# Will this change to a Trainium2 kernel pass its check?

The kernel runs 3 model parts in a row (commandr, nemotron, minicpmd) on the 8 cores of one Trainium2 chip. It is written with Tile and Bass and kept as a source tree under src/, which a build step joins into one file. The check builds it, runs it in the instruction-level simulator with the race detector on, and compares the outputs with a reference. The source before the change passes.

## The change

~~~diff
--- a/src/common/stream.py
+++ b/src/common/stream.py
@@ -51,14 +51,14 @@
             _, a, b = src.shape
             step = max(1, PIECE // (2 * b))
             pieces += [(view[:, i : min(a, i + step), :], src[:, i : min(a, i + step), :]) for i in range(0, a, step)]
-        for i, (view, src) in enumerate(pieces):
-            self._start(f"load_{key}_{i}".replace(".", "_"), tile, view, src)
-    def _start(self, name, tile, view, src):
-        tc, sem, made = self.pg.tc, self.sems[len(self.sections) % SEMS], self.sections
-        with tc.tile_critical(name=name, done={(sem, 16): [tile]}) as section:
-            self.pg.nc.sync.dma_start(out=view, in_=src).then_inc(sem, 16)
-        if len(made) >= self.depth:
-            tc.add_manual_dep(section, made[-self.depth].name, AFTER, reason="pieces in flight")
+        tc, nc, made, sem = self.pg.tc, self.pg.nc, self.sections, self.sems[len(self.sections) % SEMS]
+        with tc.tile_critical(name=f"load_{key}".replace(".", "_"), done={(sem, 16 * len(pieces)): [tile]}) as section:
+            for i, (view, src) in enumerate(pieces):
+                if i >= self.depth:
+                    nc.sync.wait_ge(sem, 16 * (i - self.depth + 1))
+                nc.sync.dma_start(out=view, in_=src).then_inc(sem, 16)
+        if len(made) > 1:
+            tc.add_manual_dep(section, made[-2].name, AFTER, reason="loads in flight")
         if self.gate is not None:
             tc.add_manual_dep(section, self.gate.ins.name, AFTER, reason="loads keep clear of an exchange")
         made.append(section)
~~~

## Review

The change replaces one critical section per piece by one section per load in src/common/stream.py. What do depth, sems, SEMS, gate and sections hold, and how does the class use them?

~~~text
$ cat -n src/common/stream.py | sed -n '1,75p'
1	from concourse import mybir
2	from src.common.base import BF, P
3	SEMS = 16
4	PIECE = 4096
5	AFTER = mybir.DependencyInfo(mybir.DependencyClass.Sync, mybir.DependencyReason.DATA)
6	class Stream:
7	    def __init__(self, pg, size, depth):
8	        self.pg, self.size, self.depth = pg, size, depth
9	        self.sems = [pg.tc.alloc_semaphore(f"stream{i}") for i in range(SEMS)]
10	        self.queue, self.open, self.head = [], [], 0
11	        self.views, self.freed, self.sections, self.gate = {}, set(), [], None
12	    def add(self, loads):
13	        self.queue += loads
14	    def pace(self, depth):
15	        self.depth = depth
16	    def hold(self, wait):
17	        self.gate = wait
18	    def _fits(self, size):
19	        if not self.open:
20	            return 0
21	        tail = self.open[0][1]
22	        if self.head > tail:
23	            if self.head + size <= self.size:
24	                return self.head
25	            return 0 if size <= tail else None
26	        return self.head if self.head + size <= tail else None
27	    def pump(self):
28	        while self.queue:
29	            key, parts, *name = self.queue[0]
30	            size = -(-sum(2 * v.shape[1] * v.shape[2] for v in parts) // 32) * 32
31	            if name:
32	                slot = self.pg.sb(name[0], [P, size // 2])
33	            else:
34	                at = self._fits(size)
35	                if at is None:
36	                    return
37	                self.open.append((key, at, at + size))
38	                self.head = at + size
39	                slot = self.pg.arena.at("ring", at, [P, size // 2], BF, "w")
40	            self.queue.pop(0)
41	            views, first = [], 0
42	            for src in parts:
43	                p, a, b = src.shape
44	                views.append(slot[0:p, first : first + a * b].rearrange("p (a b) -> p a b", b=b))
45	                first += a * b
46	            self.fill(key, slot, list(zip(views, parts)))
47	            self.views[key] = views
48	    def fill(self, key, tile, copies):
49	        pieces = []
50	        for view, src in copies:
51	            _, a, b = src.shape
52	            step = max(1, PIECE // (2 * b))
53	            pieces += [(view[:, i : min(a, i + step), :], src[:, i : min(a, i + step), :]) for i in range(0, a, step)]
54	        for i, (view, src) in enumerate(pieces):
55	            self._start(f"load_{key}_{i}".replace(".", "_"), tile, view, src)
56	    def _start(self, name, tile, view, src):
57	        tc, sem, made = self.pg.tc, self.sems[len(self.sections) % SEMS], self.sections
58	        with tc.tile_critical(name=name, done={(sem, 16): [tile]}) as section:
59	            self.pg.nc.sync.dma_start(out=view, in_=src).then_inc(sem, 16)
60	        if len(made) >= self.depth:
61	            tc.add_manual_dep(section, made[-self.depth].name, AFTER, reason="pieces in flight")
62	        if self.gate is not None:
63	            tc.add_manual_dep(section, self.gate.ins.name, AFTER, reason="loads keep clear of an exchange")
64	        made.append(section)
65	    def ready(self, key):
66	        return key in self.views
67	    def take(self, key):
68	        self.pump()
69	        self.pg.spare.until(lambda: self.ready(key))
70	        return self.views[key]
71	    def done(self, key):
72	        self.freed.add(key)
73	        while self.open and self.open[0][0] in self.freed:
74	            self.open.pop(0)
75	        self.pump()
~~~

Lines 57-64 show one semaphore from the 16 per piece, expected at 16, and a dependency on the section depth places back. Hazards now open: the in-section wait_ge may be met by increments of different transfers in flight; the reused semaphore may keep an old count; pieces of one load and its neighbours may lose order or block the queue. Where are Stream, pace, hold, fill and wait_ge used in src?

~~~text
$ grep -rnE 'Stream\(|\.pace\(|\.hold\(|\.fill\(|\.sections|wait_ge|tile_critical|clear_sem|sem_clear' src
src/nemotron/layer.py:15:    pg.spare.fill(gaps[0])
src/nemotron/layer.py:17:    pg.spare.fill(gaps[1])
src/nemotron/layer.py:20:    pg.stream.hold(wait)
src/nemotron/layer.py:21:    pg.spare.fill(gaps[2])
src/nemotron/layer.py:33:        pg.spare.fill(2000)
src/nemotron/layer.py:38:    pg.stream.pace(4)
src/nemotron/layer.py:43:    pg.stream.pace(1)
src/nemotron/layer.py:50:    pg.stream.pace(4)
src/nemotron/layer.py:57:    pg.stream.pace(1)
src/schedule.py:50:        pg.stream = Stream(pg, plan.RING, plan.DEPTH)
src/commandr/norm.py:11:            pg.stream.fill(f"c.x{t}_{i}", x, [(x[:].unsqueeze(1), src.unsqueeze(1))])
src/common/stream.py:11:        self.views, self.freed, self.sections, self.gate = {}, set(), [], None
src/common/stream.py:46:            self.fill(key, slot, list(zip(views, parts)))
src/common/stream.py:57:        tc, sem, made = self.pg.tc, self.sems[len(self.sections) % SEMS], self.sections
src/common/stream.py:58:        with tc.tile_critical(name=name, done={(sem, 16): [tile]}) as section:
src/minicpmd/mix.py:14:    pg.stream.hold(meeting.gather((mixT[:], own[:], "R p f -> S p R f", {})))
src/minicpmd/mix.py:15:    pg.spare.fill(5000)
src/minicpmd/mix.py:25:    pg.stream.hold(meeting.gather((every[:], own[:], "R p f -> S p R f", {})))
src/minicpmd/mix.py:26:    pg.spare.fill(5000)
src/minicpmd/query.py:34:    pg.stream.hold(meeting.scatter((got[:], send[:], "R p S x -> S p R x", {})))
src/minicpmd/query.py:35:    pg.spare.fill(5000)
src/minicpmd/layer.py:11:    pg.spare.fill(6000)
src/minicpmd/layer.py:12:    pg.stream.hold(meeting.gather((y[:], first, "R i n -> S (R i) n", {})))
src/minicpmd/layer.py:21:    pg.stream.pace(3)
src/minicpmd/layer.py:24:    pg.stream.pace(1)
src/minicpmd/attention.py:66:        pg.spare.fill(3000)
~~~

Which pages of docs describe tile_critical, its done counts, waits inside it, and semaphore races?

~~~text
$ grep -rnE 'tile_critical|semaphore race|done=|in flight' docs
(library or docs, not printed)
~~~

The first grep showed depths 4, 3 and 1 through pace, and plan.DEPTH in src/schedule.py line 50. The docs grep showed 02-tile.md lines 118-172: done counts start at the section's entry. What exactly are the rules for raw waits there, on a shared semaphore?

~~~text
$ cat -n docs/trainium-docs/programming-models/02-tile.md | sed -n '116,178p'
(library or docs, not printed)
~~~

The docs grep pointed to 05-dma-engines.md line 152, on two transfers in flight on one semaphore. What does the passage say about an intermediate threshold, and does order within one queue alter it?

~~~text
$ cat -n docs/trainium-docs/engines/05-dma-engines.md | sed -n '140,170p'
(library or docs, not printed)
~~~

For a semaphore listed in done=, 02-tile.md says that values count from entry and that an increment awaits the previous section's count; 05-dma-engines.md says that, when two transfers in flight share one semaphore, a wait for the earlier one's count can pass early. The count hazard needs depth above 1 with more pieces than depth in one load. Which values do DEPTH, RING and PIECE take in src?

~~~text
$ grep -rnE 'DEPTH|RING|PIECE|stream\.add|nc\.sync\.' src
src/schedule.py:50:        pg.stream = Stream(pg, plan.RING, plan.DEPTH)
src/schedule.py:51:        pg.stream.add(plan.loads(ins))
src/common/stream.py:4:PIECE = 4096
src/common/stream.py:52:            step = max(1, PIECE // (2 * b))
src/common/stream.py:59:            self.pg.nc.sync.dma_start(out=view, in_=src).then_inc(sem, 16)
src/common/store.py:13:    pg.nc.sync.dma_start(out=out[lo:hi, :], in_=full[lo:hi, :], cond=pg.pid == 0)
src/minicpmd/layer.py:13:    nc.sync.dma_start(out=pg.outs[1][0:B, :], in_=y[:], cond=pg.pid == 0)
src/minicpmd/ffn.py:48:        nc.sync.dma_start(out=dst, in_=every[4 * g : 4 * g + 4], cond=pg.pid == 0)
src/plan.py:5:RING = 104 * 1024
src/plan.py:6:DEPTH = 4
src/plan.py:9:    "ring": (RING, *ALL),
~~~

src/plan.py line 6 sets DEPTH = 4. It is also open how large the loads are. Where does src define the functions named loads and the parts handed to the stream?

~~~text
$ grep -rnE 'def loads|loads \+=|loads\.append|loads\(' src
src/nemotron/plan.py:39:def loads(ins):
src/schedule.py:51:        pg.stream.add(plan.loads(ins))
src/commandr/plan.py:28:def loads(ins):
src/minicpmd/plan.py:67:def loads(ins):
src/plan.py:39:def loads(ins):
src/plan.py:40:    first, second = commandr.loads(ins), nemotron.loads(ins)
src/plan.py:42:    return first[:cut] + second[:1] + first[cut:] + second[1:2] + minicpmd.early(ins) + second[2:] + minicpmd.loads(ins)
~~~

src/plan.py line 42 orders the loads of commandr, nemotron and minicpmd. How large are commandr's loads, which run first with DEPTH 4?

~~~text
$ cat -n src/commandr/plan.py | sed -n '1,60p'
1	from src.common.base import P
2	from src.common.stream import k_tiles
3	from src.commandr.config import CHUNK, CHUNKS, FF, FT, HEADS, KT, TILES
4	BUFFERS = {
5	    "c_x": (4096, "c_norm", "c_norm", 6),
6	    "c_xh": (8192, "c_norm", "c_norm", 3),
7	    "c_stats": (192, "c_norm", "c_norm", 2),
8	    "c_small": (8, "c_norm", "c_norm", 24),
9	    "c_hT": (24576, "c_norm", "c_ffn"),
10	    "c_rows": (384, "c_norm", "c_norm", 2),
11	    "c_twice": (768, "c_norm", "c_norm", 2),
12	    "c_cos": (768, "c_norm", "c_ffn"),
13	    "c_sin": (768, "c_norm", "c_ffn"),
14	    "pair_swap": (256, "c_norm", "c_ffn"),
15	    "c_raw": (4608, "c_qkv", "c_ffn"),
16	    "c_qk": (3840, "c_ffn", "c_ffn"),
17	    "c_v": (768, "c_ffn", "c_ffn"),
18	    "c_glu_t": (1536, "c_ffn", "c_ffn", 2),
19	    "c_glu_a": (1536, "c_ffn", "c_ffn", 2),
20	    "c_mixT": (3072, "c_ffn", "n_qkv"),
21	    "c_hidT": (5376, "c_ffn", "n_qkv"),
22	    "c_part": (2048, "c_out", "n_qkv", 5),
23	    "c_xr": (2048, "c_ffn", "n_qkv", 4),
24	    "y0": (1024, "c_out", "end", 3),
25	}
26	BANKS = {"c_flip": (6, 7), "c_qkv": (0, 1, 2, 3, 4, 5), "c_ff": (6, 7, 0), "out_acc": (2, 3, 4, 5, 6, 7)}
27	GROUP = 8
28	def loads(ins):
29	    q, k, v, o, gate, up, down = (ins[f"commandr_w_{n}"] for n in ("q", "k", "v", "o", "gate", "up", "down"))
30	    out = []
31	    for k0 in range(0, KT, GROUP):
32	        out.append((f"c.qkv{k0 // GROUP}", [k_tiles(q, k0, k0 + GROUP, 0, P * HEADS), k_tiles(k, k0, k0 + GROUP, 0, P), k_tiles(v, k0, k0 + GROUP, 0, P)]))
33	    for j in range(0, FT, 2):
34	        cols = (P * j, min(FF, P * (j + 2)))
35	        out += [(f"c.{n}{j // 2}", [k_tiles(w, 0, KT, *cols)]) for n, w in (("gate", gate), ("up", up))]
36	    x = ins["commandr_x"]
37	    for c in range(CHUNKS):
38	        cols = (CHUNK * c, CHUNK * (c + 1))
39	        out.append((f"c.out{c}", [k_tiles(o, 0, HEADS, *cols), k_tiles(down, 0, FT, *cols)]))
40	        out += [(f"c.x{c}{t}", [k_tiles(x, t, t + 1, *cols)], "c_xr") for t in range(TILES)]
41	    return out
~~~

pace moves between 4, 3 and 1, while commandr loads run at DEPTH 4. What are CHUNK, FT, HEADS and KT, which fix the pieces of c.qkv, c.gate and c.out?

~~~text
$ grep -rnE '^(CHUNKS?|FT|FF|HEADS|KT|D|T|TILES|P)\b.*=|^[A-Z, ]+ = .*' src/commandr/config.py
1:T, D = 384, 4096
2:TILES, KT = 3, 32
3:HEADS, E = 4, 128
4:FF, FT = 896, 7
5:EPS, SCALE = 1e-5, 0.088388348
6:CHUNK, CHUNKS = 1024, 4
~~~

The piece count also depends on the shape that k_tiles returns. How does src/common/stream.py build it, below the lines read so far?

~~~text
$ grep -rnE 'k_tiles|rearrange|return ' src/common/stream.py
20:            return 0
24:                return self.head
25:            return 0 if size <= tail else None
26:        return self.head if self.head + size <= tail else None
44:                views.append(slot[0:p, first : first + a * b].rearrange("p (a b) -> p a b", b=b))
66:        return key in self.views
70:        return self.views[key]
76:def k_tiles(w, k0, k1, n0, n1):
77:    return w[P * k0 : P * k1, n0:n1].rearrange("(k p) n -> p k n", p=P)
~~~

The simulator's view of two transfers on one queue stays open. Does the DMA documentation state that transfers issued on one queue complete in order, per engine or as a whole?

~~~text
$ grep -rnE 'FIFO|in order|out of order|in-order|out-of-order' docs/trainium-docs/engines/05-dma-engines.md
(library or docs, not printed)
~~~

config.py gives CHUNK 1024, HEADS 4, FT 7. With b = 1024, step is 4096 / 2048 = 2, so c.out makes 2 + 4 = 6 pieces at depth 4. The grep pointed to 05-dma-engines.md line 131: what completion order does it state within one ring?

~~~text
$ cat -n docs/trainium-docs/engines/05-dma-engines.md | sed -n '129,133p'
(library or docs, not printed)
~~~

Line 131 says that the increment lands after every earlier write from the same SDMA engine. The simulator's own rule for an intermediate wait was not seen. The rule on line 152 of 05-dma-engines.md and the six pieces of c.out at depth 4 weigh most. Does the check report the new wait?

## Verdict

1. The change puts all pieces of a load in one tile_critical section, on one semaphore, and replaces the per-piece dependency by wait_ge(sem, 16 * (i - depth + 1)).
2. Before, stream.py gave each piece its own section, listed at 16, with neighbouring pieces on different semaphores and a Sync dependency on the section depth places back.
3. src/plan.py line 6 sets DEPTH 4. In commandr, c.out joins o (4 rows of tiles) and down (FT = 7), each 1024 columns wide. With PIECE 4096, step is 2, giving 2 + 4 = 6 pieces.
4. At i = 4 the wait is for 16 above entry, while four transfers can give 64. At i = 5 it is for 32. Line 152 of 05-dma-engines.md says that such a wait can pass on a later transfer's increments, and the order that line 131 gives an increment is stated for the writes of one SDMA engine. This hazard should fire as a semaphore race; the detector's own rule was not seen, so the report itself is likely.
5. At depth 1 the wait equals the sum of all issued increments, so it is exact.
6. Reuse of a semaphore after 16 loads is closed by 02-tile.md line 157: for a semaphore listed in done=, the count at entry is added to the body's own wait_ge, and an increment awaits the previous section's count.
7. The tile is released at 16 * len(pieces), the full sum, so its readers are covered.
8. A cycle on the SP queue, through the dependency made[-2], the gate or a ring slot, was not worked through and stays open, but weighs less.

Forecast: semaphore race.

## The check

~~~text
tile_stack_commandr_nemotron_minicpmd.py: 47 modules, 1593 lines
E   concourse.bass_interp.WorkerRaceCondition: Worker process crashed during simulation: 1 (exit code 1), 2 (exit code 1), 3 (exit code 1), 4 (exit code 1), 5 (exit code 1), 6 (exit code 1), 7 (exit code 1), 8 (exit code 1)
E   Worker 1 raised bass_rust.SemaphoreRace: SP (I-1180) waits for semaphore $103 stream2 >= 32, which can be met by SP (I-1175) (incremented it to 32) and also by SP (I-1178) (incremented it to 80): on hardware the wait may pass after either.
E   (The other workers' errors are in this exception's `raised`, and on stderr.)
1 failed
~~~

## Finding the cause

The check did report the race: SP waits for stream2 >= 32, met by I-1175 at 32 and by I-1178 at 80. Do the lines of the changed fill show room for one semaphore per piece in flight, with the waits exact?

~~~text
$ cat -n src/common/stream.py | sed -n '46,66p'
46	            self.fill(key, slot, list(zip(views, parts)))
47	            self.views[key] = views
48	    def fill(self, key, tile, copies):
49	        pieces = []
50	        for view, src in copies:
51	            _, a, b = src.shape
52	            step = max(1, PIECE // (2 * b))
53	            pieces += [(view[:, i : min(a, i + step), :], src[:, i : min(a, i + step), :]) for i in range(0, a, step)]
54	        tc, nc, made, sem = self.pg.tc, self.pg.nc, self.sections, self.sems[len(self.sections) % SEMS]
55	        with tc.tile_critical(name=f"load_{key}".replace(".", "_"), done={(sem, 16 * len(pieces)): [tile]}) as section:
56	            for i, (view, src) in enumerate(pieces):
57	                if i >= self.depth:
58	                    nc.sync.wait_ge(sem, 16 * (i - self.depth + 1))
59	                nc.sync.dma_start(out=view, in_=src).then_inc(sem, 16)
60	        if len(made) > 1:
61	            tc.add_manual_dep(section, made[-2].name, AFTER, reason="loads in flight")
62	        if self.gate is not None:
63	            tc.add_manual_dep(section, self.gate.ins.name, AFTER, reason="loads keep clear of an exchange")
64	        made.append(section)
65	    def ready(self, key):
66	        return key in self.views
~~~

The bound on lanes depends on the largest depth. Do all calls of pace in src stay at or below 4, and does anything outside the class use its semaphores?

~~~text
$ grep -rnE '\.pace\(|stream\.(sems|depth|sections)|\bSEMS\b|DEPTH' src
src/nemotron/layer.py:38:    pg.stream.pace(4)
src/nemotron/layer.py:43:    pg.stream.pace(1)
src/nemotron/layer.py:50:    pg.stream.pace(4)
src/nemotron/layer.py:57:    pg.stream.pace(1)
src/schedule.py:50:        pg.stream = Stream(pg, plan.RING, plan.DEPTH)
src/common/stream.py:3:SEMS = 16
src/common/stream.py:9:        self.sems = [pg.tc.alloc_semaphore(f"stream{i}") for i in range(SEMS)]
src/common/stream.py:54:        tc, nc, made, sem = self.pg.tc, self.pg.nc, self.sections, self.sems[len(self.sections) % SEMS]
src/minicpmd/layer.py:21:    pg.stream.pace(3)
src/minicpmd/layer.py:24:    pg.stream.pace(1)
src/plan.py:6:DEPTH = 4
~~~

The lines show that all pieces of a load share one semaphore, and the calls of pace give 4, 3 and 1 with DEPTH 4; the 16 semaphores divide into four groups of four. Does one semaphore per piece in flight, with exact waits, pass the check?

The message names SP's wait I-1180 on stream2 >= 32, which I-1175 (to 32) and I-1178 (to 80) can both meet. Line 59 of src/common/stream.py puts every piece of a load on one semaphore, and line 58, new in the change, waits for 16 * (i - depth + 1). Tile adds a listed semaphore's count at entry to the body's wait_ge: 32 is 16 + 16 and 80 is 16 + 4 * 16, with four pieces in flight. A load with more pieces than depth, such as c.out with 6 at depth 4, reaches this wait at i = 4 while pieces 1 to 3 may already add to the same count. Before the change, neighbouring pieces had different semaphores, and no section held a wait_ge of its own.

~~~diff
--- a/src/common/stream.py
+++ b/src/common/stream.py
@@ -1,6 +1,7 @@
 from concourse import mybir
 from src.common.base import BF, P
 SEMS = 16
+LANES = 4
 PIECE = 4096
 AFTER = mybir.DependencyInfo(mybir.DependencyClass.Sync, mybir.DependencyReason.DATA)
 class Stream:
@@ -51,11 +52,15 @@
             _, a, b = src.shape
             step = max(1, PIECE // (2 * b))
             pieces += [(view[:, i : min(a, i + step), :], src[:, i : min(a, i + step), :]) for i in range(0, a, step)]
-        tc, nc, made, sem = self.pg.tc, self.pg.nc, self.sections, self.sems[len(self.sections) % SEMS]
-        with tc.tile_critical(name=f"load_{key}".replace(".", "_"), done={(sem, 16 * len(pieces)): [tile]}) as section:
+        tc, nc, made = self.pg.tc, self.pg.nc, self.sections
+        first, lanes = LANES * len(made) % SEMS, min(self.depth, len(pieces))
+        sems = self.sems[first : first + LANES][:lanes]
+        done = {(sem, 16 * len(pieces[lane::lanes])): [tile] for lane, sem in enumerate(sems)}
+        with tc.tile_critical(name=f"load_{key}".replace(".", "_"), done=done) as section:
             for i, (view, src) in enumerate(pieces):
-                if i >= self.depth:
-                    nc.sync.wait_ge(sem, 16 * (i - self.depth + 1))
+                sem = sems[i % lanes]
+                if i >= lanes:
+                    nc.sync.wait_ge(sem, 16 * (i // lanes))
                 nc.sync.dma_start(out=view, in_=src).then_inc(sem, 16)
         if len(made) > 1:
             tc.add_manual_dep(section, made[-2].name, AFTER, reason="loads in flight")
~~~

The kernel likely passes. Piece i waits for exactly the i // lanes earlier pieces on its own semaphore, so no other increment can meet the wait. The group of four semaphores returns four loads later. A cycle of waits on the SP queue was not worked through and remains the main risk.

~~~text
tile_stack_commandr_nemotron_minicpmd.py: 47 modules, 1598 lines
Relative error of output 0 in the simulator: 4.643e-03
Relative error of output 1 in the simulator: 8.159e-03
Relative error of output 2 in the simulator: 9.229e-03
1 passed
~~~

The fix was run again with one part left out at a time (lines of the changed kernel):
- src/common/stream.py:4: needed; without it: E   NameError: name 'LANES' is not defined
- src/common/stream.py:54: needed; without it: E   NameError: name 'sems' is not defined
- src/common/stream.py:57: needed; without it: E   NameError: name 'sem' is not defined

## Why

In src/common/stream.py the changed fill puts all pieces of a load on one stream semaphore and, inside the section, waits for 16 * (i - depth + 1) while up to depth pieces are in flight. The check stopped with a SemaphoreRace: SP's wait I-1180 for stream2 >= 32 can be met by I-1175, which raised it to 32, and also by I-1178, which raised it to 80. The message does not name the load; c.out, with six pieces at depth 4, is one that reaches such a wait. The fix spread the pieces over up to four semaphores, so each wait equals the sum of the increments already issued on its semaphore within the section, and the check passed. In these runs, a wait below the sum of the increments already issued on its semaphore failed, while pieces in flight together on different semaphores passed.

Read before the verdict: src/common/stream.py:1-75, docs/trainium-docs/programming-models/02-tile.md:116-178, docs/trainium-docs/engines/05-dma-engines.md:140-170, src/commandr/plan.py:1-60, docs/trainium-docs/engines/05-dma-engines.md:129-133.
